# Will this change to a Trainium2 kernel pass its check?

The kernel runs 3 model parts in a row (eva02, sana, gemma270) on the 8 cores of one Trainium2 chip. It is written with Tile and Bass and kept as a source tree under src/, which a build step joins into one file. The check builds it, runs it in the instruction-level simulator with the race detector on, and compares the outputs with a reference. The source before the change passes.

## The change

~~~diff
--- a/src/common/exchange.py
+++ b/src/common/exchange.py
@@ -22,8 +22,19 @@
         for _, route in self._arms():
             self._send(name, out, in_, route(1))
         self.cc.wait_inc(self.sem[name], PAIR_INC, acquire=[out])
+    def to_first(self, name, slot, in_):
+        for rank, route in self._arms():
+            if rank:
+                self._send(name, slot(rank), in_, route(rank))
+    def on_first(self, name, out):
+        for rank, route in self._arms():
+            if rank == 0:
+                core = route.__defaults__[1]
+                total = sum(bin(get_cc_xor_peer_info(core + r, r).peer_dma_mask).count("1") for r in range(1, 8))
+                self.cc.wait_inc(self.sem[name], total, acquire=[out])
+                yield core
 def buffers(t):
     return [t[n][:] for n in ("all_a", "all_b", "own", "h2T_par", "stat_par", "part_in", "every", "h2T_s_par", "part_s_in", "x_in", "x2_all", "parts")]
-def opened(tc, t):
-    return tc.collective(replica_groups=GROUPS, shared_outs=buffers(t), sems=len(NAMES))
+def opened(tc, t, rows):
+    return tc.collective(replica_groups=GROUPS, shared_outs=buffers(t) + [r[:, :] for r in rows], sems=len(NAMES))
 
--- /dev/null
+++ b/src/common/outputs.py
@@ -0,0 +1,13 @@
+from src.common.ops import BF16
+class Gathered:
+    def __init__(self, env, name, tile, width, out):
+        self.env, self.name, self.tile, self.width, self.out = env, name, tile, width, out
+        self.rows = env.nc.dram_tensor(name + "_rows", [1024, width], BF16)
+    def send(self, ex):
+        ex.to_first(self.name, lambda rank: self.rows[rank * 128:rank * 128 + 128, :], self.tile[:, 0:self.width])
+    def store(self, ex):
+        nc = self.env.nc
+        for _ in ex.on_first(self.name, self.rows[:, :]):
+            nc.gpsimd.dma_start(out=self.out[0:128, :], in_=self.tile[:, 0:self.width])
+            nc.gpsimd.dma_start(out=self.out[128:1024, :], in_=self.rows[128:1024, :])
+
--- a/src/common/stream.py
+++ b/src/common/stream.py
@@ -53,7 +53,12 @@
         self.pump(s)
     def settle(self):
         self.credit = {n: (None, 0) for n in self.credit}
-def rows(src, k, cols=None):
+def by_rows(src, k0, k1, pick=lambda v: v, cols=None, step=1):
     src = src[:, :] if cols is None else src[:, cols]
-    return src.rearrange("(k p) c -> p k c", k=k)
+    out = []
+    for k in range(k0, k1, step):
+        n = min(step, k1 - k)
+        part = src[k * 128:(k + n) * 128, :].rearrange("(k p) c -> p k c", k=n)
+        out.append((lambda v, a=k - k0, b=k - k0 + n: pick(v)[:, a:b], part))
+    return out
 
--- a/src/eva02/attention.py
+++ b/src/eva02/attention.py
@@ -42,15 +42,22 @@
     s.pe.wait(*pr.turned[Q, 1])
     mx.prepare(0)
     mix.open(0, mx.read[0] + mx.read[1])
+    warm(7, 3)
     rows = mx.rows(0, 6)
     warm(7, 4)
-    end = mix.chunk(0, 2, rows + [pr.read["val", 1]], between=lambda r: mx.unit(4 + r // 2, r % 2, 3))
+    s.pe.wait(*pr.read["val", 1])
+    def between(r):
+        mx.unit(4 + r // 2, r % 2, 3)
+        if r < 2:
+            warm(4, 2)
+    end = mix.chunk(0, 2, rows, between)
     mx.prepare(1)
     mix.open(1, [])
+    warm(7, 3)
     rows = mx.rows(1, 6)
     warm(7, 4)
     mix.divide(0, 2, end, on_act=False)
-    end = mix.chunk(1, 3, rows)
+    end = mix.chunk(1, 3, rows, between=lambda r: warm(7, 2) if r < 2 else None)
     for i in range(2):
         s.hold(*mix.s_read[i][0], env.arena.pairs[i])
     mix.divide(1, 3, end, on_act=True)
--- a/src/eva02/gate.py
+++ b/src/eva02/gate.py
@@ -1,65 +1,37 @@
 from src.common.ops import FN, MULT
-OWN = {(i, j): (4, 5, 6, 7, 2, 3)[2 * j + i] for i in range(2) for j in range(3)}
-PAR = {(i, j): (0, 1, 4, 5, 6, 7)[2 * j + i] for i in range(2) for j in range(3)}
-class Gate:
-    def __init__(self, env, s, t):
-        self.env, self.s, self.t, self.nc, self.ar = env, s, t, env.nc, env.arena
-        self.silu, self.hid, self.read, self.n = {}, {}, {}, 0
-    def _open(self, banks, i, j):
-        for w in self.read.get(banks[i, j], []):
-            self.s.pe.wait(*w)
-        key, cols = ("e_b_gate", "e_b_up")[i], slice(j * 448, j * 448 + 448)
-        self.env.rows.open(self.env.consts.ones, self.ar.bank(banks[i, j])[:, 0:448], key, cols)
-    def _product(self, banks, src, k, i, j):
-        w = self.loads[k][1][:, i, j * 448:j * 448 + 448]
-        v = self.nc.tensor.matmul(self.ar.bank(banks[i, j])[:, 0:448], src[:, k, :], w, start=False, stop=k == 7)
-        return self.s.pe.sig(v) if k == 7 else v
-    def chunk(self, tile, banks, j, done):
-        nc, s, t, n = self.nc, self.s, self.t, self.n
-        self.n += 1
-        gate, up = banks[0, j], banks[1, j]
+ORDER = (((0, 0), 2), ((0, 1), 3), ((1, 0), 0), ((1, 1), 1), ((0, 2), 2), ((1, 2), 3))
+def run(env, s, t):
+    nc, ar, c = env.nc, env.arena, env.consts
+    loads, silu, hid, read, last = {}, {}, {}, {}, {}
+    for n, ((tile, j), pair) in enumerate(ORDER):
+        src, banks, done = t[("h2T", "h2T_par")[tile]], (2 * pair, 2 * pair + 1), []
+        if j not in loads:
+            loads[j] = [env.stream.take(s) for _ in range(2)]
+        for w in read.get(pair, []):
+            s.pe.wait(*w)
+        for i in range(2):
+            env.rows.open(c.ones, ar.bank(banks[i])[:, 0:448], ("e_b_gate", "e_b_up")[i], slice(j * 448, j * 448 + 448))
+        for i in range(2):
+            for k in range(8):
+                v = nc.tensor.matmul(ar.bank(banks[i])[:, 0:448], src[:, k, :], loads[j][i][1][:, k, :], start=False, stop=k == 7)
+            done.append(s.pe.sig(v))
+            if tile:
+                env.stream.give(s, loads[j][i][0], done[i])
         out = t["hid"][:, tile, j * 448:j * 448 + 448]
         s.act.wait(s.pe, done[0])
         if n > 2:
-            s.act.wait(s.dve, self.hid[n - 3])
-        self.silu[n] = s.act.sig(nc.scalar.activation(out=t["silu"][:, n % 3], in_=self.ar.bank(gate)[:, 0:448], func=FN.Silu))
+            s.act.wait(s.dve, hid[n - 3])
+        silu[n] = s.act.sig(nc.scalar.activation(out=t["silu"][:, n % 3], in_=ar.bank(banks[0])[:, 0:448], func=FN.Silu))
         s.dve.wait(s.pe, done[1])
-        s.dve.wait(s.act, self.silu[n])
-        self.hid[n] = s.dve.sig(nc.vector.tensor_tensor(out=out, in0=self.ar.bank(up)[:, 0:448], in1=t["silu"][:, n % 3], op=MULT))
-        s.dve.wait(s.dve, self.hid[n])
-        self.last = s.dve.sig(nc.vector.bn_stats(out=t["stat"][:, tile, 6 * j:6 * j + 6], in_=out))
-        self.read[gate], self.read[up] = [(s.act, self.silu[n])], [(s.dve, self.hid[n])]
-    def own(self):
-        done = {}
-        self.loads = [None] * 8
-        for i, j in OWN:
-            self._open(OWN, i, j)
-        for k in range(8):
-            self.loads[k] = self.env.stream.take(self.s)
-            for j in range(3):
-                for i in range(2):
-                    done[i, j] = self._product(OWN, self.t["h2T"], k, i, j)
-        for j in range(3):
-            self.chunk(0, OWN, j, (done[0, j], done[1, j]))
-    def partner(self):
-        for j in range(3):
-            done = []
-            for i in range(2):
-                self._open(PAR, i, j)
-                for k in range(8):
-                    p = self._product(PAR, self.t["h2T_par"], k, i, j)
-                done.append(p)
-            self.chunk(1, PAR, j, done)
-        for n, _ in self.loads:
-            self.env.stream.give(self.s, n, p)
-def run(env, s, t):
-    gate, s0 = Gate(env, s, t), env.arena.pairs
-    gate.own()
-    gate.partner()
-    s.hold(s.dve, gate.last, t["stat"], t["hid"])
-    for pair, banks in ((0, (0, 1)), (1, (2, 3)), (2, (4, 5)), (3, (6, 7))):
-        for b in banks:
-            s.hold(*gate.read[b][0], s0[pair])
-    env.nc.scalar.preload_act_table_set("abs_reciprocal_sqrt_and_small")
-    s.uses(t["h2T"], t["h2T_par"], t["silu"], env.consts.half, env.rows.tile)
+        s.dve.wait(s.act, silu[n])
+        hid[n] = s.dve.sig(nc.vector.tensor_tensor(out=out, in0=ar.bank(banks[1])[:, 0:448], in1=t["silu"][:, n % 3], op=MULT))
+        s.dve.wait(s.dve, hid[n])
+        stat = s.dve.sig(nc.vector.bn_stats(out=t["stat"][:, tile, 6 * j:6 * j + 6], in_=out))
+        read[pair] = last[pair] = [(s.act, silu[n]), (s.dve, hid[n])]
+    for pair, readers in last.items():
+        for r in readers:
+            s.hold(*r, ar.pairs[pair])
+    s.hold(s.dve, stat, t["stat"], t["hid"])
+    nc.scalar.preload_act_table_set("abs_reciprocal_sqrt_and_small")
+    s.uses(t["h2T"], t["h2T_par"], t["silu"], c.half, env.rows.tile)
 
--- a/src/eva02/loads.py
+++ b/src/eva02/loads.py
@@ -1,12 +1,13 @@
-from src.common.stream import Load, rows
+from src.common.stream import Load, by_rows
 def loads(g):
-    out = [Load((3, 8, 128), [(lambda v, i=i: v[:, i], rows(g(n), 8)) for i, n in enumerate(("w_q", "w_k", "w_v"))])]
-    for k0, n in ((0, 3), (3, 3), (6, 2)):
-        out.append(Load((n, 1024), [(lambda v: v, rows(g("w_o")[k0 * 128:(k0 + n) * 128, :], n))]))
-    for k in range(8):
-        out.append(Load((2, 1344), [(lambda v, i=i: v[:, i], g(n)[k * 128:k * 128 + 128, :]) for i, n in enumerate(("w_gate", "w_up"))]))
+    qkv = [part for i, n in enumerate(("w_q", "w_k", "w_v")) for part in by_rows(g(n), 0, 8, lambda v, i=i: v[:, i], step=8)]
+    out = [Load((3, 8, 128), qkv)]
+    for a, b in ((0, 3), (3, 6), (6, 8)):
+        out.append(Load((b - a, 1024), by_rows(g("w_o"), a, b)))
+    for j in range(3):
+        out += [Load((8, 448), by_rows(g(n), 0, 8, cols=slice(j * 448, j * 448 + 448), step=2)) for n in ("w_gate", "w_up")]
     for u in range(3):
-        out.append(Load((3, 1024), [(lambda v: v, rows(g("w_down")[u * 384:(u + 1) * 384, :], 3))]))
+        out.append(Load((3, 1024), by_rows(g("w_down"), 3 * u, 3 * u + 3)))
     w = g("w_down")
     out.append(Load((2, 1024), [(lambda v: v[:, 0], w[1152:1280, :]), (lambda v: v[0:64, 1], w[1280:1344, :])]))
     return out
--- a/src/gemma270/layer.py
+++ b/src/gemma270/layer.py
@@ -1,7 +1,7 @@
 from src.gemma270 import attend, leave, mlp, project
-def run(env, t, ex, out):
-    pairs, section = env.arena.pairs, env.lanes.section
-    with section("g_attention") as s:
+def attention_section(env, t, ex):
+    pairs = env.arena.pairs
+    with env.lanes.section("g_attention") as s:
         h = project.first_norm(env, s, t)
         sq = project.products(env, s, t, h)
         ready = project.turned(env, s, t, sq)
@@ -15,6 +15,8 @@
         s.uses(*(t[x] for x in names.split()), env.vec_a.cols, env.consts.half, env.consts.small, *pairs)
     ex.gather("x2", t["x2_all"][:], t["x2_g"][:].rearrange("p k b -> p (k b)"))
     env.stream.settle()
+def mlp_sections(env, t, ex, out):
+    pairs, section = env.arena.pairs, env.lanes.section
     with section("g_mlp") as s:
         n = mlp.norm(env, s, t)
         mlp.down(env, s, t, mlp.gate_up(env, s, t, n))
--- a/src/gemma270/loads.py
+++ b/src/gemma270/loads.py
@@ -1,13 +1,13 @@
-from src.common.stream import Load, rows
+from src.common.stream import Load, by_rows
 KEY_TILES = ((0, 0, 9), (0, 9, 17), (1, 0, 9), (1, 9, 17))
 def keys(g, i):
     b, t0, t1 = KEY_TILES[i]
     return [Load((t1 - t0, 256), [(lambda v: v, g("k_past")[b, 0].rearrange("(p t) e -> p t e", p=128)[:, t0:t1, :])])]
 def weights(g):
-    out = [Load((3, 1024), [(lambda v: v, rows(g("w_q")[0:384, :], 3))]), Load((2, 1024), [(lambda v: v, rows(g("w_q")[384:640, :], 2))])]
-    out.append(Load((2, 5, 256), [(lambda v, i=i: v[:, i], rows(g(n), 5)) for i, n in enumerate(("w_k", "w_v"))]))
-    out += [Load((n, 640), [(lambda v: v, rows(g("w_o")[k * 128:(k + n) * 128, :], n))]) for k, n in ((0, 5), (5, 3))]
-    out.append(Load((2, 5, 256), [(lambda v, i=i: v[:, i], rows(g(n), 5)) for i, n in enumerate(("w_gate", "w_up"))]))
-    out.append(Load((2, 640), [(lambda v: v, rows(g("w_down"), 2))]))
+    out = [Load((n, 1024), by_rows(g("w_q"), k, k + n)) for k, n in ((0, 3), (3, 2))]
+    out.append(Load((2, 5, 256), [x for i, n in enumerate(("w_k", "w_v")) for x in by_rows(g(n), 0, 5, lambda v, i=i: v[:, i], step=5)]))
+    out += [Load((n, 640), by_rows(g("w_o"), k, k + n, step=2)) for k, n in ((0, 5), (5, 3))]
+    out.append(Load((2, 5, 256), [x for i, n in enumerate(("w_gate", "w_up")) for x in by_rows(g(n), 0, 5, lambda v, i=i: v[:, i], step=5)]))
+    out.append(Load((2, 640), by_rows(g("w_down"), 0, 2, step=2)))
     return out
 
--- a/src/sana/layer.py
+++ b/src/sana/layer.py
@@ -17,16 +17,18 @@
     s.hold(*x3, t["x3"])
     s.uses(*(t[n] for n in ("xh_s", "hT_s", "every", "qT", "bd", "mix_s", "mixT", "rden", "y")))
     s.uses(env.consts.half, env.vec_b.cols, env.rows.tile, *env.arena.pairs)
-def run(env, t, ex, loads):
-    section, nc = env.lanes.section, env.nc
-    with section("s_enter") as s:
+def enter_section(env, t, ex, loads):
+    with env.lanes.section("s_enter") as s:
         enter.run(env, s, t, hidden.down_own(env, s, t, loads))
     ex.gather("states", t["every"][:], t["state"][:])
     env.stream.settle()
-    with section("s_attention") as s:
+def attention_section(env, t, ex):
+    with env.lanes.section("s_attention") as s:
         attention(env, s, t)
     ex.to_partner("h2_s", t["h2T_s_par"][:], t["h2T_s"][:])
     env.stream.settle()
+def mlp_sections(env, t, ex):
+    section, nc = env.lanes.section, env.nc
     with section("s_up") as s:
         nc.scalar.preload_act_table_set("gelu_apprx_tanh_and_others")
         up, down = [], []
--- a/src/sana/loads.py
+++ b/src/sana/loads.py
@@ -1,13 +1,13 @@
-from src.common.stream import Load, rows
-def three(w, k0, n=3):
-    return Load((n, 1152), [(lambda v: v, rows(w[k0 * 128:(k0 + n) * 128, :], n))])
+from src.common.stream import Load, by_rows
+def three(w, u):
+    return Load((3, 1152), by_rows(w, 3 * u, 3 * u + 3))
 def loads(g):
-    out = [three(g(n), 3 * u) for n in ("w_k", "w_v", "w_q", "w_o") for u in range(3)]
+    out = [three(g(n), u) for n in ("w_k", "w_v", "w_q", "w_o") for u in range(3)]
     for k in range(0, 9, 2):
         n = min(2, 9 - k)
-        out.append(Load((n, 1440), [(lambda v: v, rows(g("w_mup")[k * 128:(k + n) * 128, :], n))]))
-    out += [three(g("w_mdown"), 3 * u) for u in range(3)]
+        out.append(Load((n, 1440), by_rows(g("w_mup"), k, k + n)))
+    out += [three(g("w_mdown"), u) for u in range(3)]
     w = g("w_mdown")
-    out.append(Load((3, 1152), [(lambda v: v[:, 0:2], rows(w[1152:1408, :], 2)), (lambda v: v[0:32, 2], w[1408:1440, :])]))
+    out.append(Load((3, 1152), by_rows(w, 9, 11) + [(lambda v: v[0:32, 2], w[1408:1440, :])]))
     return out
 
--- a/src/schedule.py
+++ b/src/schedule.py
@@ -1,5 +1,5 @@
 from src.common import exchange
-from src.common.ops import BF16, GROUPS
+from src.common.outputs import Gathered
 from src.eva02 import layer as eva02_layer
 from src.eva02 import loads as eva02_loads
 from src.eva02 import plan as eva02_plan
@@ -12,9 +12,9 @@
 def add_loads(env):
     e, s, g = (lambda n: env.ins["eva02_" + n]), (lambda n: env.ins["sana_" + n]), (lambda n: env.ins["gemma270_" + n])
     eva, sana, st = eva02_loads.loads(e), sana_loads.loads(s), env.stream
-    st.add(eva[:12])
+    st.add(eva[:10])
     st.add(gemma_loads.keys(g, 0))
-    st.add(eva[12:])
+    st.add(eva[10:])
     st.add(gemma_loads.keys(g, 1))
     st.add(sana[:9])
     st.add(gemma_loads.keys(g, 2))
@@ -25,17 +25,16 @@
 def run(env, outs):
     add_loads(env)
     t = env.arena.place_all(eva02_plan.PLAN | sana_plan.PLAN | gemma_plan.plan())
-    with exchange.opened(env.tc, t) as cc:
+    y0, y1 = (Gathered(env, f"y{i}", t[n], w, outs[i]) for i, (n, w) in enumerate((("y", 1024), ("y1", 1152))))
+    with exchange.opened(env.tc, t, [y0.rows, y1.rows]) as cc:
         ex = exchange.Exchange(env.tc, cc)
-        loads = eva02_layer.run(env, t, ex)
-        sana_layer.run(env, t, ex, loads)
-        gemma_layer.run(env, t, ex, outs[2])
-    store(env, t, outs)
-def store(env, t, outs):
-    for name, src, out, width in (("y0_all", "y", outs[0], 1024), ("y1_all", "y1", outs[1], 1152)):
-        rows = env.nc.dram_tensor(name, [1024, width], BF16)
-        with env.tc.collective(replica_groups=GROUPS, shared_outs=[rows[:, :]], sems=1) as cc:
-            inc = cc.remote_dma_broadcast_einops(rows[:, :].rearrange("(r p) f -> r p f", p=128), t[src][:, 0:width], remote_sem=cc.sems[0], repeat="R p f -> S R p f")
-            cc.wait_inc(cc.sems[0], inc, acquire=[rows[:, :]])
-        env.nc.sync.dma_start(out=out[:, :], in_=rows[:, :])
+        sana_layer.enter_section(env, t, ex, eva02_layer.run(env, t, ex))
+        y0.send(ex)
+        sana_layer.attention_section(env, t, ex)
+        y0.store(ex)
+        sana_layer.mlp_sections(env, t, ex)
+        y1.send(ex)
+        gemma_layer.attention_section(env, t, ex)
+        y1.store(ex)
+        gemma_layer.mlp_sections(env, t, ex, outs[2])
 
~~~

## Review

The change moves the output gathering inside the collective. This grep asks where src/ places, writes and reads the tiles y and y1, whose contents now leave earlier.

~~~text
$ grep -rnE '"y"|"y1"|\by1?\b.*rden|y0|y1' src
src/sana/layer.py:18:    s.uses(*(t[n] for n in ("xh_s", "hT_s", "every", "qT", "bd", "mix_s", "mixT", "rden", "y")))
src/sana/layer.py:57:            y.append((s.dve, s.dve.sig(nc.vector.tensor_tensor(out=t["y1"][:, cols], in0=t["x3"][:, cols], in1=env.arena.bank(1 + n)[:, 0:384], op=ADD))))
src/sana/layer.py:58:        s.hold(*y[2], t["y1"])
src/sana/plan.py:17:    "y1": ([128, 1152], BF16, "work", 22144),
src/sana/enter.py:7:    nc, ar, x, xh, v = env.nc, env.arena, t["y"], t["xh_s"], env.vec_b
src/sana/attend.py:33:        nc.tensor.matmul(ar.bank(5 + n)[:, 0:384], c.ident, t["y"][:, cols], start=False, stop=False)
src/schedule.py:35:    for name, src, out, width in (("y0_all", "y", outs[0], 1024), ("y1_all", "y1", outs[1], 1152)):
src/common/exchange.py:4:NAMES = ("h_a", "h_b", "mix", "h2", "stats", "part", "states", "h2_s", "part_s", "tokens", "x2", "parts", "y0", "y1")
src/gemma270/hand.py:7:        v = nc.tensor.transpose(ar.bank16(bank)[:, k * 128:k * 128 + 128], t["y1"][:, k * 128:k * 128 + 128], env.consts.ident)
src/eva02/plan.py:20:    "y": ([128, 1152], BF16, "work", 19840),
src/eva02/hidden.py:76:    return s.dve.sig(env.nc.vector.tensor_tensor(out=t["y"][:, c5], in0=t["x2"][:, c5], in1=env.arena.bank(2 + ch), op=ADD))
~~~

The grep shows y at work offset 19840 in src/eva02/plan.py and y1 at work offset 22144 in src/sana/plan.py, with attend.py, enter.py and hand.py as readers. This read asks which other sana tiles occupy those offsets.

~~~text
$ cat -n src/sana/plan.py | sed -n '1,50p'
1	from src.common.ops import BF16, F32
2	PLAN = {
3	    "xh_s": ([128, 1152], BF16, "work", 0),
4	    "hT_s": ([128, 9, 128], BF16, "work", 2304),
5	    "kk": ([128, 1152], BF16, "work", 4608),
6	    "vv": ([128, 36, 33], BF16, "work", 6912),
7	    "state": ([128, 297], BF16, "work", 9312),
8	    "every": ([128, 8, 297], BF16, "land", 6336),
9	    "qT": ([128, 9, 128], BF16, "work", 14688),
10	    "bd": ([128, 9, 132], BF16, "work", 16992),
11	    "mix_s": ([128, 1152], BF16, "work", 9920),
12	    "mixT": ([128, 9, 128], BF16, "work", 12224),
13	    "rden": ([128, 3, 12], F32, "work", 14528),
14	    "x3": ([128, 1152], F32, "work", 26752),
15	    "h2T_s": ([128, 9, 128], BF16, "work", 31360),
16	    "hidT_s": ([128, 2, 12, 128], BF16, "work", 33664),
17	    "y1": ([128, 1152], BF16, "work", 22144),
18	    "part_s": ([128, 1152], BF16, "work", 24448),
19	    "h2T_s_par": ([128, 9, 128], BF16, "land", 11104),
20	    "part_s_in": ([128, 1152], BF16, "land", 13408),
21	}
~~~

The same grep placed y in src/eva02/plan.py at line 20, and the tile list there is unread. This read asks what sizes and offsets the EVA tiles have, among them hid, silu, stat and h2T that the new gate code uses.

~~~text
$ cat -n src/eva02/plan.py | sed -n '1,50p'
1	from src.common.ops import BF16, F32
2	PLAN = {
3	    "trig": ([128, 2, 1024], BF16, "work", 0),
4	    "expand": ([128, 2, 1024], BF16, "work", 4096),
5	    "angles": ([128, 2, 8, 32], BF16, "work", 8192),
6	    "raw": ([128, 3, 1024], BF16, "work", 9216),
7	    "turn_a": ([128, 2, 512], F32, "work", 15360),
8	    "turn_b": ([128, 2, 512], F32, "work", 19456),
9	    "probs": ([128, 6, 2, 512], BF16, "work", 23552),
10	    "recip": ([128, 512], F32, "work", 35840),
11	    "x_own": ([128, 1024], BF16, "work", 39936),
12	    "xh": ([128, 1024], BF16, "work", 41984),
13	    "hT_a": ([128, 4, 128], BF16, "work", 44032),
14	    "hT_b": ([128, 4, 128], BF16, "work", 45056),
15	    "x2": ([128, 1024], F32, "work", 0),
16	    "h2T": ([128, 8, 128], BF16, "work", 4096),
17	    "silu": ([128, 3, 448], BF16, "work", 6144),
18	    "hid": ([128, 2, 1344], BF16, "work", 8832),
19	    "hidT": ([128, 2, 11, 128], BF16, "work", 14208),
20	    "y": ([128, 1152], BF16, "work", 19840),
21	    "part_out": ([128, 1024], BF16, "work", 22144),
22	    "stat": ([128, 2, 18], F32, "work", 24192),
23	    "stat_all": ([128, 2, 2, 18], F32, "work", 24352),
24	    "own": ([128, 8, 128], BF16, "land", 0),
25	    "h2T_par": ([128, 8, 128], BF16, "land", 2048),
26	    "part_in": ([128, 1024], BF16, "land", 4096),
27	    "stat_par": ([128, 2, 18], F32, "land", 6144),
28	    "all_a": ([128, 8, 512], BF16, "cache", 0),
29	    "all_b": ([128, 8, 512], BF16, "cache", 8192),
30	    "val": ([128, 8, 128], BF16, "cache", 18432),
31	    "qk": ([128, 2, 1024], BF16, "cache", 20480),
32	    "m_row": ([128, 1024], BF16, "cache", 24576),
33	    "mix": ([128, 8, 128], BF16, "cache", 26624),
34	    "max_part": ([128, 8, 2, 2], F32, "cache", 28672),
35	    "max_neg": ([128, 2, 8], BF16, "cache", 28800),
36	    "max_t": ([128, 4, 2], F32, "cache", 28864),
37	}
~~~

The plans put y at work 19840 to 22144 and y1 at work 22144 to 24448, 1152 BF16 columns of 2 bytes each; listed sana tiles do not overlap y. This read asks for the stream slot view and order, since a new gate load of 8 by 448 columns is larger than an old 2 by 1344 one.

~~~text
$ cat -n src/common/stream.py | sed -n '1,60p'
1	from src.common.arena import BF16, SLOTS, SLOT
2	class Load:
3	    def __init__(self, shape, parts):
4	        self.shape, self.parts = shape, parts
5	class Stream:
6	    def __init__(self, tc, arena):
7	        self.nc, self.arena = tc.nc, arena
8	        self.filled = [tc.alloc_semaphore(f"filled{i}") for i in range(SLOTS)]
9	        self.level = [0] * SLOTS
10	        self.slots = [arena.place(f"slot{i}", [128, SLOT // 2], BF16, "ring", i * SLOT) for i in range(SLOTS)]
11	        self.loads, self.issued, self.taken, self.credit, self.target = [], 0, 0, {}, {}
12	    def add(self, loads):
13	        self.loads += loads
14	    def slot(self, n):
15	        return self.slots[n % SLOTS]
16	    def view(self, n):
17	        shape = self.loads[n].shape
18	        size = 1
19	        for d in shape:
20	            size *= d
21	        flat = self.slot(n)[:, 0:size]
22	        if len(shape) == 1:
23	            return flat
24	        names = " ".join("abc"[:len(shape)])
25	        return flat.rearrange(f"p ({names}) -> p {names}", **dict(zip("abc", shape)))
26	    def pump(self, s, upto=None, after=None):
27	        if after:
28	            self.nc.sync.wait_ge(after[0].sem, after[1])
29	        while self.issued < min(upto or len(self.loads), len(self.loads)):
30	            n = self.issued
31	            if n >= SLOTS:
32	                if n - SLOTS not in self.credit:
33	                    return
34	                lane, count = self.credit[n - SLOTS]
35	                if lane is not None:
36	                    self.nc.sync.wait_ge(lane.sem, count)
37	            view = self.view(n)
38	            for pick, src in self.loads[n].parts:
39	                self.nc.sync.dma_start(out=pick(view), in_=src).then_inc(self.filled[n % SLOTS], 16)
40	                self.level[n % SLOTS] += 16
41	            self.target[n] = self.level[n % SLOTS]
42	            s.uses(self.slot(n))
43	            self.issued += 1
44	    def take(self, s):
45	        n = self.taken
46	        self.taken += 1
47	        s.pe.wait_dma(self.filled[n % SLOTS], self.target[n])
48	        s.late.append((self.slot(n), lambda: n in self.credit))
49	        return n, self.view(n)
50	    def give(self, s, n, count):
51	        self.credit[n] = (s.pe, count)
52	        s.hold(s.pe, count, self.slot(n))
53	        self.pump(s)
54	    def settle(self):
55	        self.credit = {n: (None, 0) for n in self.credit}
56	def rows(src, k, cols=None):
57	    src = src[:, :] if cols is None else src[:, cols]
58	    return src.rearrange("(k p) c -> p k c", k=k)
~~~

The stream views a load as the first size columns of its slot and counts 16 per part into target, so more parts raise the target alike; slot size is set in src/common/arena.py. This read asks the values of SLOT and SLOTS and the region bounds.

~~~text
$ cat -n src/common/arena.py | sed -n '1,40p'
1	from concourse import mybir
2	F32, BF16 = mybir.dt.float32, mybir.dt.bfloat16
3	SLOT, SLOTS = 7168, 14
4	SIZES = {"consts": 5120, "rows": 5120, "cache": 34816, "land": 19200, "work": 48128, "ring": SLOTS * SLOT}
5	REGIONS, TOTAL = {}, 0
6	for _name, _size in SIZES.items():
7	    REGIONS[_name] = (TOTAL, _size)
8	    TOTAL += _size
9	class Arena:
10	    def __init__(self, nc, ctx):
11	        self.nc, self.base = nc, -(-nc.sbuf_base // 64) * 64
12	        ctx.enter_context(nc.sbuf_tensor("arena", [128, TOTAL + 64], mybir.dt.uint8))
13	        self.pairs = [ctx.enter_context(nc.psum_tensor(f"pair{i}", [128, 1024], F32)) for i in range(4)]
14	    def place(self, name, shape, dtype, region, at):
15	        size = mybir.dt.size(dtype)
16	        for n in shape[1:]:
17	            size *= n
18	        start, length = REGIONS[region]
19	        assert at % 32 == 0 and at + size <= length, (name, region, at, size, length)
20	        return self.nc.alloc_sbuf_tensor_at(name, shape, dtype, offset=self.base + start + at)
21	    def place_all(self, plan):
22	        return {n: self.place(n, *p) for n, p in plan.items()}
23	    def bank(self, i):
24	        return self.pairs[i // 2][:, i % 2 * 512:i % 2 * 512 + 512]
25	    def bank16(self, i):
26	        return self.bank(i).bitcast(BF16)
~~~

SLOT is 7168 bytes with 14 slots, and an 8 by 448 BF16 load takes 8*448*2 = 7168, which fits exactly. The grep for y and y1 put the write of y at src/eva02/hidden.py line 76 and its sana readers in enter.py and attend.py. This read asks what the sana section around down_own declares for y before the new send reads it.

~~~text
$ cat -n src/sana/enter.py | sed -n '1,60p'
1	from src.common.norm import RowNorm
2	from src.common.ops import FN
3	from src.common.turn import Turner
4	from src.eva02.hidden import add_partner, residual
5	from src.gemma270 import cache
6	def first_norm(env, s, t, last, x2):
7	    nc, ar, x, xh, v = env.nc, env.arena, t["y"], t["xh_s"], env.vec_b
8	    norm = RowNorm(env, s, "s_a", 1e-5)
9	    a = residual(env, s, t, last, 0, x2)
10	    norm.chunk(x[:, 0:512], (s.dve, a))
11	    b = residual(env, s, t, last, 1, x2)
12	    s.hold(s.dve, b, x)
13	    norm.chunk(x[:, 0:128])
14	    norm.chunk(x[:, 512:1024], (s.dve, b))
15	    norm.finish()
16	    s.act.wait(s.dve, a)
17	    c = s.act.sig(nc.scalar.copy(x[:, 1024:1152], x[:, 0:128]))
18	    s.hold(s.act, c, x)
19	    q = [norm.apply(xh[:, i * 256:i * 256 + 256], x[:, i * 256:i * 256 + 256]) for i in range(4)]
20	    tiles = [(xh[:, k % 8 * 128:k % 8 * 128 + 128], q[k % 8 // 2], v("s_g_a", k), v("s_b_a", k), t["hT_s"][:, k, :]) for k in range(9)]
21	    return Turner(nc, s, ar, env.consts.ident, tiles, [6, 7, 3], [(s.act, s.act.n), (s.dve, s.dve.n)], lanes=(s.act, s.dve)).all()
22	def keys_values(env, s, t, h):
23	    nc, ar, c = env.nc, env.arena, env.consts
24	    for w in h[0:1] + h[5:6]:
25	        s.pe.wait(*w)
26	    done, banks = [], {0: (0, 1, 2), 1: (3, 4, 5)}
27	    for i, key in enumerate(("s_b_k", "s_b_v")):
28	        if i:
29	            s.pe.wait(*h[8])
30	        for n in range(3):
31	            env.rows.open(c.ones, ar.bank(banks[i][n])[:, 0:384], key, slice(n * 384, n * 384 + 384))
32	        for u in range(3):
33	            load, w = env.stream.take(s)
34	            for k in range(3):
35	                s.pe.wait(*h[u * 3 + k])
36	                for n in range(3):
37	                    v = nc.tensor.matmul(ar.bank(banks[i][n])[:, 0:384], t["hT_s"][:, u * 3 + k, :], w[:, k, n * 384:n * 384 + 384], start=False, stop=u * 3 + k == 8)
38	                    if u * 3 + k == 8:
39	                        done.append(s.pe.sig(v))
40	            env.stream.give(s, load, done[-1] if u == 2 else s.pe.sig(v))
41	    got = []
42	    for n in range(3):
43	        s.act.wait(s.pe, done[n])
44	        s.act.sig(nc.scalar.activation(out=t["kk"][:, n * 384:n * 384 + 384], in_=ar.bank(banks[0][n])[:, 0:384], func=FN.Relu))
45	    for n in range(3):
46	        s.dve.wait(s.pe, done[3 + n])
47	        out = t["vv"][:, n * 12:n * 12 + 12, 0:32]
48	        got.append(s.dve.sig(nc.vector.tensor_copy(out, ar.bank(banks[1][n])[:, 0:384].rearrange("p (a b) -> p a b", b=32))))
49	    return got
50	def state(env, s, t, v_ready):
51	    nc, ar = env.nc, env.arena
52	    s.pe.wait(s.act, s.act.n)
53	    s.pe.wait(s.pool, s.pool.n)
54	    ps = ar.bank(6)[:, 0:297].rearrange("p (j f) -> p j f", f=33)
55	    for j in range(9):
56	        s.pe.wait(s.dve, v_ready[j // 3])
57	        for q in range(4):
58	            v = nc.tensor.matmul(ps[q * 32:q * 32 + 32, j], t["kk"][:, j * 128 + q * 32:j * 128 + q * 32 + 32], t["vv"][:, 4 * j + q, :], start=True, stop=True)
59	    p = s.pe.sig(v)
60	    s.dve.wait(s.pe, p)
~~~

first_norm in src/sana/enter.py holds y at dve count b and act count c, the two ends of its writes, so the send of columns 0 to 1024 follows both. The change also adds warm calls on banks 4 and 7 in attention. This read asks the order of the warm calls in attention and the banks they name.

~~~text
$ cat -n src/eva02/attention.py | sed -n '1,66p'
1	from src.common.warm import spin
2	from src.eva02.mixing import Mixing
3	from src.eva02.project import K, Q, V, Projections
4	from src.eva02.scores import Maxima
5	from src.gemma270 import cache
6	def run(env, s, t):
7	    pr, mx, mix = Projections(env, s, t), Maxima(env, s, t), Mixing(env, s, t)
8	    warm = lambda bank, n: spin(env.nc, s, env.arena, bank, env.consts.ident, t["raw"][:, K, 0:512], n, [])
9	    for u in ((K, 0), (K, 1), (Q, 0)):
10	        pr.matmuls(u, range(4))
11	    for u in ((K, 0), (K, 1), (Q, 0)):
12	        pr.finish(u, range(4, 8))
13	    pr.turn((K, 0))
14	    pr.turn((K, 1))
15	    env.stream.pump(s, 14, after=(s.pe, pr.last))
16	    pr.matmuls((V, 0), range(4))
17	    pr.turn((Q, 0))
18	    pr.finish((V, 0), range(4, 8))
19	    pr.matmuls((Q, 1), range(4))
20	    for u in ((K, 0), (K, 1), (Q, 0)):
21	        s.pe.wait(*pr.turned[u])
22	    mx.unit(0, 0, 0, [pr.read[K, 1]])
23	    mx.unit(0, 1, 1, [pr.read[V, 0], pr.read[Q, 0]])
24	    pr.finish((Q, 1), range(4, 8))
25	    mx.unit(1, 0, 0)
26	    pr.matmuls((V, 1), range(4))
27	    pr.turn((Q, 1), on_pool=True)
28	    mx.unit(1, 1, 1)
29	    pr.finish((V, 1), range(4, 8))
30	    env.stream.give(s, pr.load, pr.last)
31	    cache.load_values(env, s, t, s.pe, pr.last)
32	    mx.unit(2, 0, 0)
33	    pr.values(0, 6, pr.free[6])
34	    mx.unit(2, 1, 1)
35	    pr.values(1, 4, [pr.read[V, 1], pr.read[Q, 1]])
36	    s.pe.wait(*pr.free[7][0])
37	    mx.unit(3, 0, 0)
38	    warm(7, 3)
39	    mx.unit(3, 1, 1)
40	    warm(7, 4)
41	    mx.read[3] = [pr.read["val", 0]]
42	    s.pe.wait(*pr.turned[Q, 1])
43	    mx.prepare(0)
44	    mix.open(0, mx.read[0] + mx.read[1])
45	    rows = mx.rows(0, 6)
46	    warm(7, 4)
47	    end = mix.chunk(0, 2, rows + [pr.read["val", 1]], between=lambda r: mx.unit(4 + r // 2, r % 2, 3))
48	    mx.prepare(1)
49	    mix.open(1, [])
50	    rows = mx.rows(1, 6)
51	    warm(7, 4)
52	    mix.divide(0, 2, end, on_act=False)
53	    end = mix.chunk(1, 3, rows)
54	    for i in range(2):
55	        s.hold(*mix.s_read[i][0], env.arena.pairs[i])
56	    mix.divide(1, 3, end, on_act=True)
57	    names = ("all_a", "all_b", "raw", "trig", "turn_a", "turn_b", "qk", "val", "probs", "m_row", "max_part", "max_neg", "max_t", "recip", "mix")
58	    s.uses(*(t[n] for n in names), env.consts.half, env.vec_a.cols)
~~~

The attention source gives the order of warm calls. This read asks which pairs and probs mixing.py's open and chunk use, when between runs and which waits stand before each bank is overwritten.

~~~text
$ cat -n src/eva02/mixing.py | sed -n '1,80p'
1	from src.common.ops import FN, MULT
2	ROWS = [slice(0, 64), slice(64, 128)]
3	PROBS = 6
4	class Mixing:
5	    def __init__(self, env, s, t):
6	        self.s, self.t, self.nc, self.ar, self.c = s, t, env.nc, env.arena, env.consts
7	        self.n, self.s_read, self.p_read, self.rec_read = 0, [[], []], [None] * PROBS, []
8	    def open(self, ch, waits):
9	        for w in waits:
10	            self.s.pe.wait(*w)
11	        self.ahead = [self._dots(ch, r) for r in range(2)]
12	    def chunk(self, ch, out_pair, waits, between=None):
13	        for w in waits:
14	            self.s.pe.wait(*w)
15	        exps = []
16	        for r in range(9):
17	            if r < 8:
18	                exps.append(self._scores(ch, r))
19	                if between:
20	                    between(r)
21	            if r > 0:
22	                self._products(r - 1, out_pair, exps[r - 1])
23	        return self.s.pe.n
24	    def _dots(self, ch, r):
25	        k, c5 = self.n % 2, slice(ch * 512, ch * 512 + 512)
26	        self.n += 1
27	        for w in self.s_read[k]:
28	            self.s.pe.wait(*w)
29	        for h in range(2):
30	            qk = self.t["qk"]
31	            self.nc.tensor.matmul(self.ar.pairs[k][:, h * 512:h * 512 + 512], qk[ROWS[h], 1, r * 128:r * 128 + 128], qk[ROWS[h], 0, c5], start=True, stop=False)
32	        return k, (self.n - 1) % PROBS
33	    def _scores(self, ch, r):
34	        nc, s, t = self.nc, self.s, self.t
35	        k, slot = self.ahead[r] if r < 2 else self._dots(ch, r)
36	        c5 = slice(ch * 512, ch * 512 + 512)
37	        for h in range(2):
38	            one = slice(h * 64, h * 64 + 1)
39	            v = nc.tensor.matmul(self.ar.pairs[k][:, h * 512:h * 512 + 512], self.c.ones[one, :], t["m_row"][one, c5], start=False, stop=True)
40	        p = s.pe.sig(v)
41	        if self.p_read[slot]:
42	            s.act.wait(*self.p_read[slot])
43	        s.act.wait(s.pe, p)
44	        a = s.act.sig(nc.scalar.activation(out=t["probs"][:, slot].rearrange("p h c -> p (h c)"), in_=self.ar.pairs[k][:, :], func=FN.Exp, scale=0.125))
45	        self.s_read[k] = [(s.act, a)]
46	        return slot, a
47	    def _products(self, r, out_pair, exp):
48	        nc, s, t = self.nc, self.s, self.t
49	        slot, a = exp
50	        s.pe.wait(s.act, a)
51	        for b in range(2):
52	            for h in range(2):
53	                lhs = self.c.ones[:, 0:64] if b else t["val"][:, r, h * 64:h * 64 + 64]
54	                v = nc.tensor.matmul(self.ar.pairs[out_pair][ROWS[h], b * 512:b * 512 + 512], lhs, t["probs"][:, slot, h, :], start=r == 0, stop=r == 7)
55	        self.p_read[slot] = (s.pe, s.pe.sig(v))
56	    def divide(self, ch, out_pair, ready, on_act):
57	        nc, s, t, rec = self.nc, self.s, self.t, self.t["recip"]
58	        o = self.ar.pairs[out_pair]
59	        if on_act:
60	            for w in self.rec_read:
61	                s.act.wait(*w)
62	            s.act.wait(s.pe, ready)
63	            a = s.act.sig(nc.scalar.activation(out=rec[:], in_=o[:, 512:1024], func=FN.Ln))
64	            s.act.wait(s.act, a)
65	            a = s.act.sig(nc.scalar.activation(out=rec[:], in_=rec[:], func=FN.Exp, scale=-1.0))
66	            s.dve.wait(s.act, a)
67	        else:
68	            s.dve.wait(s.pe, ready)
69	            a = s.dve.sig(nc.vector.reciprocal(out=rec[:], in_=o[:, 512:1024]))
70	            s.dve.wait(s.dve, a)
71	        n = s.dve.sig(nc.vector.tensor_tensor(out=t["mix"][:, ch * 4:ch * 4 + 4, :].rearrange("p a b -> p (a b)"), in0=o[:, 0:512], in1=rec[:], op=MULT))
72	        self.rec_read = [(s.dve, n)]
73	        s.hold(s.dve, n, o)
~~~

The row and unit functions decide what banks 6 and 7 hold when the new warms write bank 7. This read asks for the waits and readers of pair 3 in src/eva02/scores.py, and how rows uses bank 6.

~~~text
$ cat -n src/eva02/scores.py | sed -n '1,50p'
1	from src.common.ops import MAX, MULT, X
2	ROWS = [slice(0, 64), slice(64, 128)]
3	class Maxima:
4	    def __init__(self, env, s, t):
5	        self.s, self.t, self.nc, self.ar, self.c = s, t, env.nc, env.arena, env.consts
6	        self.read = {}
7	    def unit(self, i, half, pair, free=()):
8	        nc, s, qk, banks = self.nc, self.s, self.t["qk"], self.ar.pairs[pair]
9	        for w in list(free) + self.read.get(pair, []):
10	            s.pe.wait(*w)
11	        for h in range(2):
12	            r = ROWS[h]
13	            v = nc.tensor.matmul(banks[:, h * 512:h * 512 + 512], qk[r, 0, i * 128:i * 128 + 128], qk[r, 1, half * 512:half * 512 + 512], start=True, stop=True)
14	        p = s.pe.sig(v)
15	        s.dve.wait(s.pe, p)
16	        n = s.dve.sig(nc.vector.tensor_reduce(out=self.t["max_part"][:, i, half], in_=banks[:].rearrange("p (h c) -> p h c", h=2), axis=X, op=MAX))
17	        self.read[pair] = [(s.dve, n)]
18	    def prepare(self, ch):
19	        nc, s, t = self.nc, self.s, self.t
20	        i4 = slice(ch * 4, ch * 4 + 4)
21	        s.dve.wait(s.dve, s.dve.n)
22	        n = s.dve.sig(nc.vector.tensor_tensor(out=t["max_t"][:], in0=t["max_part"][:, i4, 0], in1=t["max_part"][:, i4, 1], op=MAX))
23	        s.dve.wait(s.dve, n)
24	        self.ready = s.dve.sig(nc.vector.tensor_scalar(out=t["max_neg"][:, :, i4].rearrange("p h i -> p i h"), in0=t["max_t"][:], scalar1=-1.0, scalar2=None, op0=MULT))
25	    def rows(self, ch, bank):
26	        nc, s, t = self.nc, self.s, self.t
27	        for w in self.read[bank // 2]:
28	            s.pe.wait(*w)
29	        s.pe.wait(s.dve, self.ready)
30	        ps = self.ar.bank(bank)
31	        for h in range(2):
32	            for j in range(4):
33	                v = nc.tensor.matmul(ps[h * 64:h * 64 + 1, j * 128:j * 128 + 128], t["max_neg"][:, h, ch * 4 + j:ch * 4 + j + 1], self.c.ident, start=True, stop=True)
34	        p = s.pe.sig(v)
35	        c5 = slice(ch * 512, ch * 512 + 512)
36	        s.dve.wait(s.pe, p)
37	        s.act.wait(s.pe, p)
38	        n = s.dve.sig(nc.vector.tensor_copy(t["m_row"][0:1, c5], ps[0:1, :]))
39	        a = s.act.sig(nc.scalar.copy(t["m_row"][64:65, c5], ps[64:65, :]))
40	        self.read[bank // 2] = [(s.dve, n), (s.act, a)]
41	        return self.read[bank // 2]
~~~

mixing.py shows between runs before products(r-1), so warm on bank 4 precedes the first product. After open(1), the new warm(7, 3) stands before rows(1, 6), whose wait on mx.read[3] covers the DVE reduce of pair 3. This read asks what spin writes and waits for.

~~~text
$ cat -n src/common/warm.py | sed -n '1,20p'
1	def spin(nc, s, arena, bank, lhsT, rhs, n, ready):
2	    for w in ready:
3	        s.pe.wait(*w)
4	    width = rhs.shape[-1]
5	    for _ in range(n):
6	        v = nc.tensor.matmul(arena.bank(bank)[:, 0:width], lhsT, rhs, start=True, stop=True)
7	    return s.pe.sig(v)
~~~

src/common/warm.py line 6 writes the bank with start=True and takes no wait when ready is empty, so the new warm(7, 3) after open(1) has no wait on the last reduce of pair 3. This grep asks what docs/ says about the race detector's ordering rule and its checks inside PSUM.

~~~text
$ grep -rnE '[Rr]ace.?[Dd]etect|detect_race' docs
(library or docs, not printed)
~~~

The docs lines in 02-psum.md near 206 report that unordered accesses by two engines to one bank and quadrant are raised by the race detector, so semaphore order decides. The question left for the check: does the spin on bank 7 after mix.open(1, []) collide with the DVE maximum of pair 3?

## Verdict

1. The change reorders gate loads, gathers y and y1 onto the first core and adds warm matmuls in src/eva02/attention.py.
2. Stream: an 8 by 448 BF16 load is 8*448*2 = 7168 bytes, equal to SLOT (arena.py line 3); pump adds 16 per part to the target that take waits for (stream.py lines 38-47), and give records a PE count. Closed.
3. y lies at work 19840-22144, clear of the sana plan. enter.py lines 12 and 18 hold it after its writes; sana/layer.py line 58 holds y1. Closed for the sends' sources.
4. warm(4, 2) and warm(7, 2) inside between precede products(0) (mixing.py lines 16-22), which starts with start=True; the val 1 wait and the rows waits precede them. Closed.
5. The new warm(7, 3) after mix.open(1, []) fires. Chunk 0's last unit(7, 1, 3) leaves a DVE tensor_reduce reading banks 6 and 7 (scores.py line 16). Before, rows(1, 6) waited on read[3] and ready (lines 27-29) ahead of warm(7, 4). Now spin writes bank 7 with no wait (warm.py lines 5-6). The intervening PE waits are on ACT exps (mixing.py lines 28, 50), and those exps wait on PE alone (lines 41-44). PE write and DVE read are unordered: data race.

Forecast: data race.

## The check

~~~text
tile_stack_eva02_sana_gemma270.py: 42 modules, 1621 lines
E   concourse.bass_interp.WorkerRaceCondition: Worker process crashed during simulation: 1 (exit code 1), 2 (exit code 1), 3 (exit code 1), 4 (exit code 1), 5 (exit code 1), 6 (exit code 1), 7 (exit code 1), 8 (exit code 1)
E   Worker 1 raised bass_rust.PsumBankConflict: PSUM bank conflict (core 0): PE WRITE(pair3) and the earlier DVE READ(pair3) both use PSUM bank 7, partitions 0-31, and nothing orders them: the earlier instruction is DVE instruction #45 and engine PE is only synchronized with DVE instructions through #44. Two engines may not access one 2048-byte PSUM bank within the same 32-partition quadrant at the same time, reads included and whether or not their bytes overlap (here partitions 0-127 on DVE and 0-127 on PE): the bank is one single-ported RAM per partition and the hardware does not arbitrate. On trn2 the NEFF runs to completion and NRT reports TRAINIUM_NC_ERROR_TYPE_PSUM_COLLISION (NRT_EXEC_COMPLETED_WITH_ERR, code 1004), a colliding read can return corrupted data and a colliding Activation or DVE write is mostly dropped; measured for every pairing of a PE write, an Activation read or write and a DVE read or write in one block, clean across quadrants and across banks. Order the two with a semaphore wait, or put them on different banks. (neuron-cc's scheduler fences such pairs, in a p
E   Prior Instruction I-767 : DVE TensorReduce wait:S[pe0]>=54 out=[dt.float32@timed_kernel/max_part_165_set+30:[[32, 128], [1, 2]]] in=[dt.float32@pair3_set:[[1024, 128], [512, 2], [1, 512]]] op=AluOpType.max axis=AxisListType.X  update:S[dve0]++1 layer=timed_kernel
E   Current Instruction I-786 :  PE Matmult out=[dt.float32@pair3_set+512:[[1024, 128], [1, 512]]] in=[dt.bfloat16@timed_kernel/raw_137_set+1024:[[3072, 128], [1, 512]], dt.bfloat16@timed_kernel/tables_b_109_set:[[384, 128], [1, 128]]] start_tensor_calc=True stop_tensor_calc=True tile_size=(128, 128) tile_position=(0, 0)  layer=timed_kernel
E   Prior READ AP: PhysicalAccessPattern(ap=[[1024, 128], [512, 2], [1, 512]], offset=0, dtype=dt.float32, dynamic_ap_info=None, memref='pair3', memsetref='pair3_set', shape_register=None, bass_ap=None)
E   Current WRITE AP: PhysicalAccessPattern(ap=[[1024, 128], [1, 512]], offset=512, dtype=dt.float32, dynamic_ap_info=None, memref='pair3', memsetref='pair3_set', shape_register=None, bass_ap=None)
E   Prior Instruction Traceback:
E     File "test_sim_stack_eva02_sana_gemma270.py", line 1161, in test_tile_stack_eva02_sana_gemma270
E       _rtest()
E     File "test_sim_stack_eva02_sana_gemma270.py", line 867, in test_tile_stack_eva02_sana_gemma270
E       _ret = tile_stack_eva02_sana_gemma270_kernel(tc, ins, outs)
E     File "src/main.py:17, in tile_stack_eva02_sana_gemma270_kernel
E       schedule__run(common_env__Env(tc, common_arena__Arena(tc.nc, ctx), ins), outs)
E     File "src/schedule.py:31, in schedule__run
E       sana_layer__enter_section(env, t, ex, eva02_layer__run(env, t, ex))
E     File "src/eva02/layer.py:12, in eva02_layer__run
E       eva02_attention__run(env, s, t)
E     File "src/eva02/attention.py:53, in eva02_attention__run
E       end = mix.chunk(0, 2, rows, between)
E     File "src/eva02/mixing.py:20, in chunk
E       between(r)
E     File "src/eva02/attention.py:50, in between
E       mx.unit(4 + r // 2, r % 2, 3)
E     File "src/eva02/scores.py:16, in unit
E       n = s.dve.sig(nc.vector.tensor_reduce(out=self.t["max_part"][:, i, half], in_=banks[:].rearrange("p (h c) -> p h c", h=2), axis=common_ops__X, op=common_ops__MAX))
E   Current Instruction Traceback:
E     File "test_sim_stack_eva02_sana_gemma270.py", line 1161, in test_tile_stack_eva02_sana_gemma270
E       _rtest()
E     File "test_sim_stack_eva02_sana_gemma270.py", line 867, in test_tile_stack_eva02_sana_gemma270
E       _ret = tile_stack_eva02_sana_gemma270_kernel(tc, ins, outs)
E     File "src/main.py:17, in tile_stack_eva02_sana_gemma270_kernel
E       schedule__run(common_env__Env(tc, common_arena__Arena(tc.nc, ctx), ins), outs)
E     File "src/schedule.py:31, in schedule__run
E       sana_layer__enter_section(env, t, ex, eva02_layer__run(env, t, ex))
E     File "src/eva02/layer.py:12, in eva02_layer__run
E       eva02_attention__run(env, s, t)
E     File "src/eva02/attention.py:56, in eva02_attention__run
E       warm(7, 3)
E     File "src/eva02/attention.py:8, in <lambda>
E       warm = lambda bank, n: common_warm__spin(env.nc, s, env.arena, bank, env.consts.ident, t["raw"][:, eva02_project__K, 0:512], n, [])
E     File "src/common/warm.py:6, in common_warm__spin
E       v = nc.tensor.matmul(arena.bank(bank)[:, 0:width], lhsT, rhs, start=True, stop=True)
E   (The other workers' errors are in this exception's `raised`, and on stderr.)
1 failed
~~~

## Finding the cause

The check confirmed the collision asked about: PE's write to bank 7 at attention.py line 56 is not ordered after the DVE read from scores.py line 16. This patch asks whether one PE wait on mx.read[3] after mix.open(1, []) orders that pair and lets the run reach the outputs.

The message names PSUM bank 7: a PE write by spin (src/common/warm.py line 6, called from src/eva02/attention.py line 56) against the DVE tensor_reduce of src/eva02/scores.py line 16, DVE instruction 45, while PE is synchronized only through 44. That reduce belongs to the last unit on pair 3 in chunk 0. Then mix.chunk issues products(6) and products(7), and mix.open(1, []) its dots, which wait on ACT exps. The change inserted warm(7, 3) right after mix.open(1, []), ahead of mx.rows(1, 6), whose waits on read[3] and ready (lines 27-29) used to order the reduce before the first write to bank 7. The lost order is the PE wait on mx.read[3].

~~~diff
--- a/src/eva02/attention.py
+++ b/src/eva02/attention.py
@@ -53,6 +53,7 @@
     end = mix.chunk(0, 2, rows, between)
     mx.prepare(1)
     mix.open(1, [])
+    s.pe.wait(*mx.read[3][0])
     warm(7, 3)
     rows = mx.rows(1, 6)
     warm(7, 4)
~~~

The bank 7 conflict should go away, since PE waits for the last reduce of pair 3 before the spin, which still runs while DVE finishes prepare(1). The check likely passes; the DRAM sends and the first-core store are the remaining risk.

~~~text
tile_stack_eva02_sana_gemma270.py: 42 modules, 1622 lines
Relative error of output 0 in the simulator: 4.787e-03
Relative error of output 1 in the simulator: 4.311e-03
Relative error of output 2 in the simulator: 5.640e-03
1 passed
~~~

## Why

In src/eva02/attention.py the change put warm(7, 3) directly after mix.open(1, []), ahead of mx.rows(1, 6). The spin in src/common/warm.py writes PSUM bank 7, half of pair3, and with an empty ready list adds no wait. Chunk 0's last mx.unit on pair 3 had left a DVE tensor_reduce (src/eva02/scores.py line 16) reading both halves. The changed kernel stopped with PsumBankConflict: PE was synchronized with DVE only through instruction 44, and the reduce was 45. Adding s.pe.wait(*mx.read[3][0]) before that spin, with no other edit, made the check pass.

For chunk 1's first spin on bank 7, the order failed where PE had not waited for chunk 0's last pair 3 reduce, and held where PE waited first, through mx.rows before the change or directly in the patch.

Read before the verdict: src/sana/plan.py:1-50, src/eva02/plan.py:1-50, src/common/stream.py:1-60, src/common/arena.py:1-40, src/sana/enter.py:1-60, src/eva02/attention.py:1-66, src/eva02/mixing.py:1-80, src/eva02/scores.py:1-50, src/common/warm.py:1-20.
